# Will this change to a Trainium2 kernel pass its check?

The kernel runs 3 model parts in a row (sdxl, openelm, qwen317) on the 8 cores of one Trainium2 chip. It is written with Tile and Bass and kept as a source tree under src/, which a build step joins into one file. The check builds it, runs it in the instruction-level simulator with the race detector on, and compares the outputs with a reference. The source before the change passes.

## The change

~~~diff
--- a/src/common/linear.py
+++ b/src/common/linear.py
@@ -1,5 +1,6 @@
 def chain(nc, out, pairs, first=True):
     pairs = list(pairs)
     for n, (lhsT, rhs) in enumerate(pairs):
-        nc.tensor.matmul(out, lhsT, rhs, start=first and n == 0, stop=n == len(pairs) - 1)
+        made = nc.tensor.matmul(out, lhsT, rhs, start=first and n == 0, stop=n == len(pairs) - 1)
+    return made
 
--- a/src/common/mlp.py
+++ b/src/common/mlp.py
@@ -23,7 +23,4 @@
         chain(k.nc, ps[:], ((lhs(mt), rhs(c, mt)) for mt in range(mts)))
         k.copy(engines[c % len(engines)], out, ps[:])
         yield
-def run(work):
-    for _ in work:
-        pass
 
--- /dev/null
+++ b/src/common/pipeline.py
@@ -0,0 +1,45 @@
+from src.common.core import ALU, P
+from src.common.linear import chain
+class Sems:
+    def __init__(self, k):
+        self.pe, self.act, self.dve = (k.tc.alloc_semaphore(f"pipeline_{n}") for n in ("pe", "act", "dve"))
+def hidden(k, banks, reads, hid, tokens, kts, rhs, weight, mts, act, acts, bias=None):
+    nc, sems, n_mt, depth = k.nc, k.sems, len(mts), len(k.arena.banks[banks])
+    ps = [k.bank(banks, [P, tokens]) for _ in range(depth)]
+    columns = [k.tile("vectors")] if bias else []
+    done = {(sems.pe, 2 * n_mt): reads, (sems.act, n_mt): [*acts, *columns, *ps], (sems.dve, n_mt): [hid, *acts, *columns, *ps]}
+    with k.tc.tile_critical(name="mlp_hidden", done=done):
+        for i in range(2 * n_mt):
+            which, mt = divmod(i, n_mt)
+            bank, cols = ps[i % depth], slice(mts[mt], mts[mt] + P)
+            if i >= depth:
+                last = i - depth
+                nc.tensor.wait_ge(*((sems.act, last + 1) if last < n_mt else (sems.dve, last - n_mt + 1)))
+            chain(nc, bank[:], ((weight(which, n, cols), rhs(n)) for n in range(kts))).then_inc(sems.pe, 1)
+            engine = (nc.scalar, nc.vector)[which]
+            engine.wait_ge(sems.pe, i + 1)
+            if which == 0:
+                kw = {} if bias is None else {"bias": bias[0][:, mt : mt + 1]}
+                nc.scalar.activation(acts[mt][:], bank[:], act, **kw).then_inc(sems.act, 1)
+                continue
+            nc.vector.wait_ge(sems.act, mt + 1)
+            if bias is None:
+                made = nc.vector.tensor_mul(hid[:, mt, :], bank[:], acts[mt][:])
+            else:
+                made = nc.vector.scalar_tensor_tensor(out=hid[:, mt, :], in0=bank[:], scalar=bias[1][:, mt : mt + 1], in1=acts[mt][:], op0=ALU.add, op1=ALU.mult)
+            made.then_inc(sems.dve, 1)
+def down(k, banks, reads, part, outs, lhs, rhs, mts, cols):
+    nc, sems, depth = k.nc, k.sems, len(k.arena.banks[banks])
+    ps = [k.bank(banks, [P, cols]) for _ in range(depth)]
+    half = len(outs) // 2
+    done = {(sems.pe, len(outs)): reads, (sems.act, len(outs) - half): [part, *ps[0::2]], (sems.dve, half): [part, *ps[1::2]]}
+    with k.tc.tile_critical(name="mlp_down", done=done):
+        for c, out in enumerate(outs):
+            bank = ps[c % depth]
+            if c >= depth:
+                nc.tensor.wait_ge((sems.act, sems.dve)[c % 2], (c - depth) // 2 + 1)
+            chain(nc, bank[:], ((lhs(mt), rhs(c, mt)) for mt in range(mts))).then_inc(sems.pe, 1)
+            (nc.scalar, nc.vector)[c % 2].wait_ge(sems.pe, c + 1)
+            copy = (nc.scalar.copy, nc.vector.tensor_copy)[c % 2]
+            copy(out, bank[:]).then_inc((sems.act, sems.dve)[c % 2], 1)
+
--- a/src/openelm/ffn.py
+++ b/src/openelm/ffn.py
@@ -1,15 +1,28 @@
-from src.common import mlp
+from src.common import mlp, pipeline
 from src.common.core import ACT, P
 from src.common.linear import chain
 from src.openelm import config as cfg
-def work(k, half, banks):
+def parts(k, half):
     hT, hid, part = k.tile("o_h2T_all"), k.tile(f"o_hid{half}"), k.tile(f"o_part{half}")
     rhs = lambda n: hT[:, :, 32 * n + 16 * half : 32 * n + 16 * half + 16]
     weight = lambda i, n, cols: k.tile(f"o_w{('gate', 'up')[i]}{n % 4 // 2}")[:, n % 2, n // 4, cols]
     down = lambda c, mt: k.tile(f"o_wdown{c // 2}")[:, mt, cfg.PIECE * (c % 2) : cfg.PIECE * (c % 2 + 1)]
     acts = [k.tile(f"o_act{n}") for n in range(4)]
-    yield from mlp.hidden(k, banks, hid, P, cfg.KT, rhs, weight, cfg.MTS, ACT.Silu, acts)
-    yield from mlp.down(k, banks, [part[:, j, :] for j in range(4)], lambda mt: hid[:, mt, :], down, 4, cfg.PIECE)
+    first = (hid, P, cfg.KT, rhs, weight, cfg.MTS, ACT.Silu, acts)
+    return first, ([part[:, j, :] for j in range(4)], lambda mt: hid[:, mt, :], down, 4, cfg.PIECE)
+def critical(k, half, banks):
+    first, second = parts(k, half)
+    tiles = lambda *names: [k.tile(n) for n in names]
+    pipeline.hidden(k, banks, tiles("o_h2T_all", "o_wgate0", "o_wgate1", "o_wup0", "o_wup1"), *first)
+    pipeline.down(k, banks, tiles(f"o_hid{half}", "o_wdown0", "o_wdown1"), k.tile(f"o_part{half}"), *second)
+    send_parts(k, half)
+def background(k, half, banks):
+    first, second = parts(k, half)
+    yield from mlp.hidden(k, banks, *first)
+    yield from mlp.down(k, banks, *second)
+    send_parts(k, half)
+def send_parts(k, half):
+    part = k.tile(f"o_part{half}")
     k.exchange.scatter(f"o_part_all{half}", part[:], "R (S q) j c -> S (j q) R c", dst=k.tile(f"o_part_all{half}")[0:64, :, :], hold="arrived" if half == 0 else None)
 def total(k, half, group):
     ps, got = k.bank(group, [P, cfg.PIECE]), k.tile(f"o_part_all{half}")
--- a/src/qwen317/ffn.py
+++ b/src/qwen317/ffn.py
@@ -1,4 +1,4 @@
-from src.common import mlp
+from src.common import pipeline
 from src.common.core import ACT, P
 from src.common.linear import chain
 from src.qwen317 import config as cfg
@@ -9,13 +9,11 @@
     hT, hid, part = k.tile("q_hT_all"), k.tile("q_hid"), k.tile("q_part")
     rhs = lambda n: hT[:, :, 16 * n : 16 * n + 16]
     acts = [k.tile(f"q_act{n}") for n in range(6)]
-    work = mlp.hidden(k, "mm", hid, P, cfg.KT, rhs, lambda i, n, cols: weight(k, i, n, cols), cfg.MTS, ACT.Silu, acts)
     meanwhile()
-    mlp.run(work)
-    ps = [k.bank("mm", [P, 512]) for _ in range(4)]
-    for c in range(4):
-        chain(k.nc, ps[c][:], ((hid[:, mt, :], k.tile(f"q_wdown{c // 2}")[:, mt, c % 2 * 512 : c % 2 * 512 + 512]) for mt in range(6)))
-        k.copy("av"[c % 2], part[:, c, :], ps[c][:])
+    reads = [hT, *(k.tile(f"q_w{n}{j}") for n in ("gate", "up") for j in range(6))]
+    pipeline.hidden(k, "mm", reads, hid, P, cfg.KT, rhs, lambda i, n, cols: weight(k, i, n, cols), cfg.MTS, ACT.Silu, acts)
+    down = lambda c, mt: k.tile(f"q_wdown{c // 2}")[:, mt, c % 2 * 512 : c % 2 * 512 + 512]
+    pipeline.down(k, "mm", [hid, k.tile("q_wdown0"), k.tile("q_wdown1")], part, [part[:, c, :] for c in range(4)], lambda mt: hid[:, mt, :], down, len(cfg.MTS), 512)
     src = part[:].rearrange("p c n -> p (c n)").rearrange("p (j n) -> p j n", n=cfg.PIECE)
     k.exchange.scatter("q_part_all", src, "R (S q) j c -> S (j q) R c")
 def finish(k):
--- a/src/schedule.py
+++ b/src/schedule.py
@@ -2,8 +2,8 @@
 from src.common.arena import Arena
 from src.common.core import Core
 from src.common.exchange import Exchange
-from src.common.mlp import run
 from src.common.order import Filler, warm
+from src.common.pipeline import Sems
 from src.common.stages import AT
 from src.common.stream import Stream
 from src.openelm import attn as o_attn
@@ -80,9 +80,7 @@
     k.arena.set_banks(tr=(0, 1), mm=(4, 5, 2, 3), wide=(6,), stat=(7,), warm=(7,))
     y1 = ffn.begin(k, 1, "wide")
     warm(k, 12)
-    run(ffn.hidden(k, 1, "mm"))
-    run(ffn.down(k, 1, "mm"))
-    ffn.send_parts(k, 1)
+    ffn.critical(k, 1, "mm")
     resume(k, "s_red1")
     k.arena.set_banks(tr=(0, 1), mm=(2, 3, 6), bg=(4, 5), wide=(6, 3), acc=(7,), stat=(7,), warm=(7,))
     k.filler.add(ffn.background(k, 0, "bg"))
@@ -111,10 +109,10 @@
     k.exchange.open(["o_part_all0", "o_part_all1", "q_hT_all", "s_part_all0", "s_y_all1"], held=2)
     ffn.send_out(k, 1)
     k.exchange.zero(LAST)
-    run(o_ffn.work(k, 0, "mm"))
+    o_ffn.critical(k, 0, "mm")
     ffn.send_parts(k, 0)
     k.stream.gate(k.exchange.sent)
-    k.filler.add(o_ffn.work(k, 1, "bg"))
+    k.filler.add(o_ffn.background(k, 1, "bg"))
     k.filler.take(8)
     at(k, "o_red0")
     o_ffn.total(k, 0, "wide")
@@ -144,7 +142,7 @@
         k.arena = Arena(sbuf, psum, REGIONS + o_plan.REGIONS + q_plan.REGIONS)
         loads = {**load.weights(k), **o_load.weights(k), **q_load.weights(k)}
         k.stream = Stream(k, [(name, loads[name]) for name in LOADS])
-        k.exchange, k.filler = Exchange(k), Filler()
+        k.exchange, k.filler, k.sems = Exchange(k), Filler(), Sems(k)
         sdxl(k)
         openelm(k)
         qwen(k)
--- a/src/sdxl/ffn.py
+++ b/src/sdxl/ffn.py
@@ -1,4 +1,4 @@
-from src.common import mlp
+from src.common import mlp, pipeline
 from src.common.core import ACT, BF16, P
 from src.common.linear import chain
 from src.common.norms import layer_norm_pair
@@ -22,18 +22,23 @@
         k.nc.vector.tensor_mul(view(tmp[:]), turn[:, :, :, par, :], view(gain))
         k.nc.vector.tensor_add(own[:], tmp[:], bias)
         k.exchange.gather(f"s_h3T_all{par}", own[:].rearrange("p k n -> p (k n)"), "R p c -> S p R c", hold="arrived" if par == 1 else None)
-def hidden(k, par, banks):
+def hidden(k, par):
     hT, hid, bias = k.tile(f"s_h3T_all{par}"), k.tile(f"s_hid{par}"), (column(k, "sdxl_b_gate"), column(k, "sdxl_b_up"))
     rhs = lambda n: hT[:, :, n * 32 : (n + 1) * 32].rearrange("p r (h q) -> p h r q", h=2)
     weight = lambda i, n, cols: k.tile(f"s_w{('gate', 'up')[i]}{n % 2}")[:, n // 2, cols]
     acts = [k.tile(f"s_act{n}") for n in range(5)]
-    yield from mlp.hidden(k, banks, hid, 256, cfg.KT, rhs, weight, range(0, cfg.HID, P), ACT.Gelu_apprx_tanh, acts, bias)
-def down(k, par, banks):
+    return hid, 256, cfg.KT, rhs, weight, range(0, cfg.HID, P), ACT.Gelu_apprx_tanh, acts, bias
+def down(k, par, half):
     hid, part = k.tile(f"s_hid{par}"), k.tile(f"s_part{par}")
+    lhs = lambda mt: hid[:, mt, half * P : (half + 1) * P]
+    rhs = lambda c, mt: k.tile(f"s_wdown{c // 2}")[:, mt, c % 2 * 320 : c % 2 * 320 + 320]
+    return [part[:, j, half, :] for j in range(4)], lhs, rhs, cfg.HT, cfg.QUARTER
+def critical(k, par, banks):
+    tiles = lambda *names: [k.tile(n) for n in names]
+    pipeline.hidden(k, banks, tiles(f"s_h3T_all{par}", "s_wgate0", "s_wgate1", "s_wup0", "s_wup1"), *hidden(k, par))
     for half in range(2):
-        lhs = lambda mt: hid[:, mt, half * P : (half + 1) * P]
-        rhs = lambda c, mt: k.tile(f"s_wdown{c // 2}")[:, mt, c % 2 * 320 : c % 2 * 320 + 320]
-        yield from mlp.down(k, banks, [part[:, j, half, :] for j in range(4)], lhs, rhs, cfg.HT, cfg.QUARTER)
+        pipeline.down(k, banks, tiles(f"s_hid{par}", "s_wdown0", "s_wdown1"), k.tile(f"s_part{par}"), *down(k, par, half))
+    send_parts(k, par)
 def send_parts(k, par):
     part = k.tile(f"s_part{par}")
     k.exchange.scatter(f"s_part_all{par}", part[:].rearrange("p j h c -> p (j h) c"), "R (S q) a c -> S (a q) R c", hold="arrived" if par == 1 else None)
@@ -58,6 +63,7 @@
             at = 32 * j4 + 16 * half
             k.nc.sync.dma_start(out=rows[par, half, :, :, j4 * 320 : (j4 + 1) * 320], in_=every[at : at + 16, :, :])
 def background(k, par, banks):
-    yield from hidden(k, par, banks)
-    yield from down(k, par, banks)
+    yield from mlp.hidden(k, banks, *hidden(k, par))
+    for half in range(2):
+        yield from mlp.down(k, banks, *down(k, par, half))
 
~~~

## Review

The change replaces generator matmul work with tile_critical sections that use hand-placed semaphores. What do the pages under docs/ state about tile_critical, about the done argument and about the reset of a semaphore between sections?

~~~text
$ grep -rnE 'tile_critical|alloc_semaphore|done' docs
(library or docs, not printed)
~~~

docs/trainium-docs/programming-models/02-tile.md lines 118 to 173 hold rules for sections, with a statement that counts start from section entry. Which exact conditions does that page place on done and on accesses inside a body?

~~~text
$ cat -n docs/trainium-docs/programming-models/02-tile.md | sed -n '114,176p'
(library or docs, not printed)
~~~

The section page says that with done= the values of listed semaphores count from entry, that listed tiles must be finished at their value, and that the order of a body's instructions among themselves is left to the kernel. What does src/common/mlp.py before the change do about banks, engines and tiles that the new sections take over?

~~~text
$ cat -n src/common/mlp.py | sed -n '1,32p'
1	from src.common.core import ALU, P
2	from src.common.linear import chain
3	def hidden(k, banks, hid, tokens, kts, rhs, weight, mts, act, acts, bias=None):
4	    nc = k.nc
5	    for mt, at in enumerate(mts):
6	        gate, kw = k.bank(banks, [P, tokens]), {}
7	        chain(nc, gate[:], ((weight(0, n, slice(at, at + P)), rhs(n)) for n in range(kts)))
8	        if bias is not None:
9	            kw["bias"] = bias[0][:, mt : mt + 1]
10	        nc.scalar.activation(acts[mt][:], gate[:], act, **kw)
11	        yield
12	    for mt, at in enumerate(mts):
13	        up = k.bank(banks, [P, tokens])
14	        chain(nc, up[:], ((weight(1, n, slice(at, at + P)), rhs(n)) for n in range(kts)))
15	        if bias is None:
16	            nc.vector.tensor_mul(hid[:, mt, :], up[:], acts[mt][:])
17	        else:
18	            nc.vector.scalar_tensor_tensor(out=hid[:, mt, :], in0=up[:], scalar=bias[1][:, mt : mt + 1], in1=acts[mt][:], op0=ALU.add, op1=ALU.mult)
19	        yield
20	def down(k, banks, outs, lhs, rhs, mts, cols, engines="av"):
21	    for c, out in enumerate(outs):
22	        ps = k.bank(banks, [P, cols])
23	        chain(k.nc, ps[:], ((lhs(mt), rhs(c, mt)) for mt in range(mts)))
24	        k.copy(engines[c % len(engines)], out, ps[:])
25	        yield
26	def run(work):
27	    for _ in work:
28	        pass
~~~

Which set_banks calls and which fillers stand around lines 80 to 150 of src/schedule.py, where the changed calls lie?

~~~text
$ cat -n src/schedule.py | sed -n '80,155p'
80	    k.arena.set_banks(tr=(0, 1), mm=(4, 5, 2, 3), wide=(6,), stat=(7,), warm=(7,))
81	    y1 = ffn.begin(k, 1, "wide")
82	    warm(k, 12)
83	    run(ffn.hidden(k, 1, "mm"))
84	    run(ffn.down(k, 1, "mm"))
85	    ffn.send_parts(k, 1)
86	    resume(k, "s_red1")
87	    k.arena.set_banks(tr=(0, 1), mm=(2, 3, 6), bg=(4, 5), wide=(6, 3), acc=(7,), stat=(7,), warm=(7,))
88	    k.filler.add(ffn.background(k, 0, "bg"))
89	    k.filler.take(4)
90	    warm(k, 8)
91	    ffn.reduce(k, 1, y1)
92	def openelm(k):
93	    k.exchange.open(["o_kvT_all", "o_h2T_all"], held=2)
94	    k.arena.now = AT["o_in"]
95	    o_load.pad(k)
96	    k.stream.pump()
97	    k.nc.gpsimd.memset(k.tile("o_V")[:, :, :, 64:65], 1.0)
98	    o_inputs.run(k)
99	    at(k, "o_qkv")
100	    o_qkv.run(k)
101	    at(k, "o_kv")
102	    o_qkv.share_kv(k)
103	    resume(k, "o_attn")
104	    k.exchange.zero(["s_y_all1"])
105	    o_attn.attend(k)
106	    at(k, "o_wo")
107	    o_attn.project(k)
108	    k.filler.drain()
109	    warm(k, 14)
110	    resume(k, "o_ffn0")
111	    k.exchange.open(["o_part_all0", "o_part_all1", "q_hT_all", "s_part_all0", "s_y_all1"], held=2)
112	    ffn.send_out(k, 1)
113	    k.exchange.zero(LAST)
114	    run(o_ffn.work(k, 0, "mm"))
115	    ffn.send_parts(k, 0)
116	    k.stream.gate(k.exchange.sent)
117	    k.filler.add(o_ffn.work(k, 1, "bg"))
118	    k.filler.take(8)
119	    at(k, "o_red0")
120	    o_ffn.total(k, 0, "wide")
121	    at(k, "q_in")
122	    q_inputs.run(k)
123	    q_inputs.residual(k)
124	    ffn.reduce(k, 0, ffn.begin(k, 0, "wide"))
125	    k.filler.drain()
126	    k.exchange.open(["q_part_all", *LAST], held=0)
127	def qwen(k):
128	    resume(k, "q_ffn")
129	    k.arena.set_banks(tr=(0, 1), mm=(2, 3, 6, 7), bg=(4, 5), wide=(0, 1), warm=(4,))
130	    q_ffn.run(k, lambda: (ffn.send_out(k, 0), k.exchange.to_first("o_y_all0", k.tile("o_y0")[:])))
131	    o_ffn.total(k, 1, "bg")
132	    warm(k, 18)
133	    k.exchange.to_first("o_y_all1", k.tile("o_y1")[:])
134	    for par in (1, 0):
135	        ffn.store(k, par)
136	    o_ffn.store(k, 0)
137	    at(k, "q_out")
138	    q_ffn.finish(k)
139	    q_ffn.store(k)
140	    o_ffn.store(k, 1)
141	def run_all(tc, ins, outs):
142	    k = Core(tc, ins, outs)
143	    with tc.sbuf_pool(name="arena", bufs=1) as sbuf, tc.psum_pool(name="banks", bufs=1) as psum, tc.manual_schedule():
144	        k.arena = Arena(sbuf, psum, REGIONS + o_plan.REGIONS + q_plan.REGIONS)
145	        loads = {**load.weights(k), **o_load.weights(k), **q_load.weights(k)}
146	        k.stream = Stream(k, [(name, loads[name]) for name in LOADS])
147	        k.exchange, k.filler = Exchange(k), Filler()
148	        sdxl(k)
149	        openelm(k)
150	        qwen(k)
151	        k.exchange.close()
~~~

Hazards named: first, down pairs semaphores by chunk parity while banks rotate by depth, and src/schedule.py line 87 gives mm three banks; second, ps[0::2] in done; third, the vectors tile for bias; fourth, counts shared by sections; fifth, send order. Which lines set or hold the banks?

~~~text
$ grep -rnE 'set_banks|\.banks|def bank|psum|Sems|k\.sems' src
src/schedule.py:49:    k.arena.set_banks(tr=(0, 1, 6, 7), warm=(5,))
src/schedule.py:55:    k.arena.set_banks(tr=(0, 1), mm=(2, 3, 4, 5), acc=(6, 7), stat=(7,), row=(2, 3, 4, 5), wide_row=(2, 4), warm=(6,))
src/schedule.py:80:    k.arena.set_banks(tr=(0, 1), mm=(4, 5, 2, 3), wide=(6,), stat=(7,), warm=(7,))
src/schedule.py:87:    k.arena.set_banks(tr=(0, 1), mm=(2, 3, 6), bg=(4, 5), wide=(6, 3), acc=(7,), stat=(7,), warm=(7,))
src/schedule.py:129:    k.arena.set_banks(tr=(0, 1), mm=(2, 3, 6, 7), bg=(4, 5), wide=(0, 1), warm=(4,))
src/schedule.py:143:    with tc.sbuf_pool(name="arena", bufs=1) as sbuf, tc.psum_pool(name="banks", bufs=1) as psum, tc.manual_schedule():
src/schedule.py:144:        k.arena = Arena(sbuf, psum, REGIONS + o_plan.REGIONS + q_plan.REGIONS)
src/common/arena.py:40:    def __init__(self, sbuf, psum, regions):
src/common/arena.py:41:        self.sbuf, self.psum, self.regions, self.now, self.serial = sbuf, psum, pack(regions), 0, 0
src/common/arena.py:42:        self.banks, self.turn = {}, {}
src/common/arena.py:49:    def set_banks(self, **groups):
src/common/arena.py:50:        self.banks, self.turn = groups, dict.fromkeys(groups, 0)
src/common/arena.py:51:    def bank(self, group, shape, dtype=mybir.dt.float32):
src/common/arena.py:52:        choice = self.banks[group]
src/common/arena.py:56:        return self.psum.tile(list(shape), dtype, name=f"{group}_{self.serial}", offset=first * BANK_BYTES)
src/common/core.py:17:    def bank(self, group, shape, dtype=F32):
~~~

The grep over src/ lists five set_banks calls, and none lies between lines 87 and 129 of src/schedule.py, so the OpenELM call at line 114 runs with mm as banks 2, 3 and 6. Where are the vectors tile, the column helper, PIECE, MTS, HT and QUARTER defined or used?

~~~text
$ grep -rnE '"vectors"|def column|PIECE =|MTS =|HT =|KT =|QUARTER =|HID =|PIECE, |sdxl_b_gate|sdxl_b_up' src
src/sdxl/config.py:7:KT = WIDTH // 128
src/sdxl/config.py:8:SRC_KT = SRC_WIDTH // 128
src/sdxl/config.py:9:HID = HIDDEN // 8
src/sdxl/config.py:10:HT = HID // 128
src/sdxl/config.py:14:QUARTER = WIDTH // 4
src/sdxl/config.py:22:    "sdxl_w_gate": (None, ALL), "sdxl_b_gate": (ALL,), "sdxl_w_up": (None, ALL), "sdxl_b_up": (ALL,),
src/sdxl/plan.py:15:    region("vectors", [66], F32, "s_attn", "q_in"),
src/sdxl/ffn.py:26:    hT, hid, bias = k.tile(f"s_h3T_all{par}"), k.tile(f"s_hid{par}"), (column(k, "sdxl_b_gate"), column(k, "sdxl_b_up"))
src/sdxl/load.py:12:def columns(k):
src/qwen317/config.py:3:KT = WIDTH // 128
src/qwen317/config.py:4:HID = HIDDEN // 8
src/qwen317/config.py:5:MTS = range(0, HID, 128)
src/qwen317/config.py:6:PIECE = WIDTH // 8
src/common/vectors.py:4:    ("sdxl_g_c", 10), ("sdxl_b_c", 10), ("sdxl_g_m", 10), ("sdxl_b_m", 10), ("sdxl_b_gate", 5), ("sdxl_b_up", 5),
src/common/vectors.py:18:    k.nc.scalar.copy(k.tile("vectors")[:], ps[:])
src/common/vectors.py:19:def column(k, name):
src/common/vectors.py:23:            return k.tile("vectors")[:, at : at + n]
src/openelm/config.py:5:KT = WIDTH // 128
src/openelm/config.py:6:PIECE = WIDTH // 4
src/openelm/config.py:7:HID = HIDDEN // 8
src/openelm/config.py:8:MTS = [0, 128, 256, 320]
src/openelm/load.py:65:        rows = slice(j * cfg.PIECE, (j + 1) * cfg.PIECE)
~~~

vectors is in src/sdxl/plan.py line 15 and is what column returns; the same search showed src/openelm/config.py lines 6 and 8 with PIECE and four MTS entries. How does src/common/arena.py rotate the banks and place bytes?

~~~text
$ cat -n src/common/arena.py | sed -n '1,60p'
1	from concourse import mybir
2	from src.common.stages import ORDER
3	SBUF_BYTES = 191 * 1024
4	BANKS = 8
5	BANK_BYTES = 2048
6	SIZES = {mybir.dt.float32: 4, mybir.dt.bfloat16: 2}
7	class Region:
8	    def __init__(self, name, shape, dtype, first, last, load=None):
9	        self.name, self.shape, self.dtype, self.first, self.last, self.offset = name, shape, dtype, first, last, None
10	        self.load = first if load is None else load
11	        size = SIZES[dtype]
12	        for n in shape[1:]:
13	            size *= n
14	        self.bytes = -(-size // 32) * 32
15	    def meets(self, other):
16	        return self.first <= other.last and other.first <= self.last
17	WEIGHTS = [(1, 1), (1, 0.5), (0.5, 0.5), (2, 1), (1, 2), (0, 1), (1, 0), (0.25, 0.5), (0.5, 1)]
18	def pack(regions, capacity=SBUF_BYTES):
19	    for n, (a, b) in enumerate(WEIGHTS):
20	        try:
21	            return place(sorted(regions, key=lambda r: -(r.bytes**a) * (r.last - r.first + 1) ** b), capacity)
22	        except MemoryError as e:
23	            if n == len(WEIGHTS) - 1:
24	                raise e
25	def place(regions, capacity):
26	    placed = []
27	    for r in regions:
28	        busy = sorted((o.offset, o.offset + o.bytes) for o in placed if o.meets(r))
29	        at = 0
30	        for lo, hi in busy:
31	            if at + r.bytes <= lo:
32	                break
33	            at = max(at, hi)
34	        if at + r.bytes > capacity:
35	            raise MemoryError(f"no room for {r.name} ({r.bytes} bytes, stages {r.first} to {r.last}) at {at}")
36	        r.offset = at
37	        placed.append(r)
38	    return {r.name: r for r in regions}
39	class Arena:
40	    def __init__(self, sbuf, psum, regions):
41	        self.sbuf, self.psum, self.regions, self.now, self.serial = sbuf, psum, pack(regions), 0, 0
42	        self.banks, self.turn = {}, {}
43	    def check(self, name):
44	        r = self.regions[name]
45	        assert r.first <= self.now <= r.last, f"{name} is planned for {ORDER[r.first]} to {ORDER[r.last]}, not {ORDER[self.now]}"
46	    def tile(self, name):
47	        r = self.regions[name]
48	        return self.sbuf.tile(list(r.shape), r.dtype, name=name, offset=r.offset)
49	    def set_banks(self, **groups):
50	        self.banks, self.turn = groups, dict.fromkeys(groups, 0)
51	    def bank(self, group, shape, dtype=mybir.dt.float32):
52	        choice = self.banks[group]
53	        first = choice[self.turn[group] % len(choice)]
54	        self.turn[group] += 1
55	        self.serial += 1
56	        return self.psum.tile(list(shape), dtype, name=f"{group}_{self.serial}", offset=first * BANK_BYTES)
~~~

Bank tiles rotate by a turn per group (src/common/arena.py lines 52 to 56). Which tiles does the OpenELM code before the change read and write in its hidden and down work, and who sends and reads them after?

~~~text
$ cat -n src/openelm/ffn.py | sed -n '1,45p'
1	from src.common import mlp
2	from src.common.core import ACT, P
3	from src.common.linear import chain
4	from src.openelm import config as cfg
5	def work(k, half, banks):
6	    hT, hid, part = k.tile("o_h2T_all"), k.tile(f"o_hid{half}"), k.tile(f"o_part{half}")
7	    rhs = lambda n: hT[:, :, 32 * n + 16 * half : 32 * n + 16 * half + 16]
8	    weight = lambda i, n, cols: k.tile(f"o_w{('gate', 'up')[i]}{n % 4 // 2}")[:, n % 2, n // 4, cols]
9	    down = lambda c, mt: k.tile(f"o_wdown{c // 2}")[:, mt, cfg.PIECE * (c % 2) : cfg.PIECE * (c % 2 + 1)]
10	    acts = [k.tile(f"o_act{n}") for n in range(4)]
11	    yield from mlp.hidden(k, banks, hid, P, cfg.KT, rhs, weight, cfg.MTS, ACT.Silu, acts)
12	    yield from mlp.down(k, banks, [part[:, j, :] for j in range(4)], lambda mt: hid[:, mt, :], down, 4, cfg.PIECE)
13	    k.exchange.scatter(f"o_part_all{half}", part[:], "R (S q) j c -> S (j q) R c", dst=k.tile(f"o_part_all{half}")[0:64, :, :], hold="arrived" if half == 0 else None)
14	def total(k, half, group):
15	    ps, got = k.bank(group, [P, cfg.PIECE]), k.tile(f"o_part_all{half}")
16	    chain(k.nc, ps[:], ((k.tile("o_halves")[0:64, half, :], got[0:64, r, :]) for r in range(8)))
17	    k.nc.vector.tensor_add(k.tile(f"o_y{half}")[:], ps[:], k.tile("o_x1")[:])
18	def store(k, half):
19	    every, rows = k.tile(f"o_y_all{half}"), k.outs[1].rearrange("(h s q) n -> h q s n", h=2, s=8)
20	    for j in range(4):
21	        at = 32 * j + 16 * half
22	        k.nc.sync.dma_start(out=rows[half, :, :, j * cfg.PIECE : (j + 1) * cfg.PIECE], in_=every[at : at + 16, :, :])
~~~

Which tiles does the weight helper of src/qwen317/ffn.py name, and do they match the reads list q_wgate and q_wup of the change?

~~~text
$ cat -n src/qwen317/ffn.py | sed -n '1,40p'
1	from src.common import mlp
2	from src.common.core import ACT, P
3	from src.common.linear import chain
4	from src.qwen317 import config as cfg
5	def weight(k, which, n, cols):
6	    j, m = (n % 4, n // 4) if n < 12 else (4, n - 12) if n < 15 else (5, 0)
7	    return k.tile(f"q_w{('gate', 'up')[which]}{j}")[:, m, cols]
8	def run(k, meanwhile):
9	    hT, hid, part = k.tile("q_hT_all"), k.tile("q_hid"), k.tile("q_part")
10	    rhs = lambda n: hT[:, :, 16 * n : 16 * n + 16]
11	    acts = [k.tile(f"q_act{n}") for n in range(6)]
12	    work = mlp.hidden(k, "mm", hid, P, cfg.KT, rhs, lambda i, n, cols: weight(k, i, n, cols), cfg.MTS, ACT.Silu, acts)
13	    meanwhile()
14	    mlp.run(work)
15	    ps = [k.bank("mm", [P, 512]) for _ in range(4)]
16	    for c in range(4):
17	        chain(k.nc, ps[c][:], ((hid[:, mt, :], k.tile(f"q_wdown{c // 2}")[:, mt, c % 2 * 512 : c % 2 * 512 + 512]) for mt in range(6)))
18	        k.copy("av"[c % 2], part[:, c, :], ps[c][:])
19	    src = part[:].rearrange("p c n -> p (c n)").rearrange("p (j n) -> p j n", n=cfg.PIECE)
20	    k.exchange.scatter("q_part_all", src, "R (S q) j c -> S (j q) R c")
21	def finish(k):
22	    nc, got, y = k.nc, k.tile("q_part_all"), k.tile("q_y")
23	    ps = k.bank("wide", [P, cfg.PIECE])
24	    chain(nc, ps[:], ((k.ident[:], got[:, r, :]) for r in range(8)))
25	    nc.vector.tensor_add(y[:], ps[:], k.tile("q_x")[:])
26	    k.exchange.to_first("q_y_all", y[:])
27	def store(k):
28	    every, rows = k.tile("q_y_all"), k.outs[2].rearrange("(s q) n -> q s n", s=8)
29	    for j in range(8):
30	        engine = (k.nc.sync, k.nc.scalar, k.nc.gpsimd)[j % 3]
31	        engine.dma_start(out=rows[:, :, j * cfg.PIECE : (j + 1) * cfg.PIECE], in_=every[16 * j : 16 * j + 16, :, :])
~~~

The Qwen tiles match the lists of the change. What do the docs say the detector accepts as order?

~~~text
$ grep -rnE '[Rr]ace detector|race detection|PsumBankConflict|PSUM_COLLISION|RaceCondition' docs
(library or docs, not printed)
~~~

The docs search pointed to docs/trainium-docs/memories/02-psum.md lines 189 and 206. Does the page make two engines unordered on one bank a report even when times do not overlap?

~~~text
$ cat -n docs/trainium-docs/memories/02-psum.md | sed -n '186,210p'
(library or docs, not printed)
~~~

The page at docs/trainium-docs/memories/02-psum.md line 206 says that accesses of two engines to one bank and quadrant with nothing ordering them are reported, and names no condition on times. Does the check on the changed kernel report the ACT read of the reused bank in the OpenELM down section?

## Verdict

1. The change puts the hidden and down work on mm into tile_critical sections. The down of src/common/mlp.py lines 20-25 left the order of each bank's reuse to Tile; between the instructions of a body Tile adds no waits.
2. Bank wait, fires: src/schedule.py line 87 sets mm=(2, 3, 6), and the next set_banks is line 129, so o_ffn.critical, in place of the call at line 114, has depth 3. src/openelm/ffn.py line 12 gives four outs. At c=3, PE reuses ps[0]; 3 % 2 = 1 picks sems.dve, count (3-3)//2+1 = 1. That proves DVE's copy of c=1. The reader of ps[0] was c=0 on ACT, signalling sems.act. In the body DVE's c=1 has a wait for PE and none for ACT, so nothing orders ACT's read before PE's write.
3. done, also wrong: ps[0] is listed under sems.act only, although DVE copies c=3 from it.
4. SDXL (line 80) and Qwen (line 129) have four banks for four outs, so PE's bank wait in down is not reached there.
5. hidden is sound: it picks ACT or DVE by the reader's index, also at depth 3.
6. Lists: column returns vectors (src/common/vectors.py line 23), which is listed; Qwen's weight tiles match. Shared counts of semaphores listed in done start at section entry by the documentation. The diff leaves SBUF regions alone; scatter still follows its section.
7. Step 2 weighs most: a data race on the PSUM bank.

Forecast: data race.

## The check

~~~text
tile_stack_sdxl_openelm_qwen317.py: 37 modules, 1467 lines
E   concourse.bass_interp.WorkerRaceCondition: Worker process crashed during simulation: 1 (exit code 1), 2 (exit code 1), 3 (exit code 1), 4 (exit code 1), 5 (exit code 1), 6 (exit code 1), 7 (exit code 1), 8 (exit code 1)
E   Worker 1 raised bass_rust.PsumBankConflict: PSUM bank conflict (core 0): PE WRITE(mm_150_2430) and the earlier Activation READ(mm_150_2430) both use PSUM bank 2, partitions 0-31, and nothing orders them: the earlier instruction is Activation instruction #89 and engine PE is only synchronized with Activation instructions through #88. Two engines may not access one 2048-byte PSUM bank within the same 32-partition quadrant at the same time, reads included and whether or not their bytes overlap (here partitions 0-127 on Activation and 0-127 on PE): the bank is one single-ported RAM per partition and the hardware does not arbitrate. On trn2 the NEFF runs to completion and NRT reports TRAINIUM_NC_ERROR_TYPE_PSUM_COLLISION (NRT_EXEC_COMPLETED_WITH_ERR, code 1004), a colliding read can return corrupted data and a colliding Activation or DVE write is mostly dropped; measured for every pairing of a PE write, an Activation read or write and a DVE read or write in one block, clean across quadrants and across banks. Order the two with a semaphore wait, or put them on different banks. (neuron-
E   Prior Instruction I-2440 : ACT TensorCopy wait:S[stream3]>=352 out=[dt.bfloat16@o_part0_2296_set:[[1536, 128], [1, 384]]] in=[dt.float32@mm_150_2430_set:[[384, 128], [1, 384]]]  update:S[pipeline_act]++1 layer=timed_kernel
E   Current Instruction I-2454 :  PE Matmult wait:S[pipeline_dve]>=14 out=[dt.float32@mm_150_2430_set:[[384, 128], [1, 384]]] in=[dt.bfloat16@o_wdown1_1659_set+384:[[3072, 128], [1, 384]], dt.bfloat16@o_hid0_2295_set:[[512, 128], [1, 128]]] start_tensor_calc=True stop_tensor_calc=False tile_size=(128, 128) tile_position=(0, 0)  layer=timed_kernel
E   Prior READ AP: PhysicalAccessPattern(ap=[[384, 128], [1, 384]], offset=0, dtype=dt.float32, dynamic_ap_info=None, memref='mm_150_2430', memsetref='mm_150_2430_set', shape_register=None, bass_ap=None)
E   Current WRITE AP: PhysicalAccessPattern(ap=[[384, 128], [1, 384]], offset=0, dtype=dt.float32, dynamic_ap_info=None, memref='mm_150_2430', memsetref='mm_150_2430_set', shape_register=None, bass_ap=None)
E   Prior Instruction Traceback:
E     File "test_sim_stack_sdxl_openelm_qwen317.py", line 1161, in test_tile_stack_sdxl_openelm_qwen317
E       _rtest()
E     File "test_sim_stack_sdxl_openelm_qwen317.py", line 867, in test_tile_stack_sdxl_openelm_qwen317
E       _ret = tile_stack_sdxl_openelm_qwen317_kernel(tc, ins, outs)
E     File "src/main.py:8, in tile_stack_sdxl_openelm_qwen317_kernel
E       schedule__run_all(tc, ins, outs)
E     File "src/schedule.py:147, in schedule__run_all
E       schedule__openelm(k)
E     File "src/schedule.py:112, in schedule__openelm
E       openelm_ffn__critical(k, 0, "mm")
E     File "src/openelm/ffn.py:17, in openelm_ffn__critical
E       common_pipeline__down(k, banks, tiles(f"o_hid{half}", "o_wdown0", "o_wdown1"), k.tile(f"o_part{half}"), *second)
E     File "src/common/pipeline.py:44, in common_pipeline__down
E       copy(out, bank[:]).then_inc((sems.act, sems.dve)[c % 2], 1)
E   Current Instruction Traceback:
E     File "test_sim_stack_sdxl_openelm_qwen317.py", line 1161, in test_tile_stack_sdxl_openelm_qwen317
E       _rtest()
E     File "test_sim_stack_sdxl_openelm_qwen317.py", line 867, in test_tile_stack_sdxl_openelm_qwen317
E       _ret = tile_stack_sdxl_openelm_qwen317_kernel(tc, ins, outs)
E     File "src/main.py:8, in tile_stack_sdxl_openelm_qwen317_kernel
E       schedule__run_all(tc, ins, outs)
E     File "src/schedule.py:147, in schedule__run_all
E       schedule__openelm(k)
E     File "src/schedule.py:112, in schedule__openelm
E       openelm_ffn__critical(k, 0, "mm")
E     File "src/openelm/ffn.py:17, in openelm_ffn__critical
E       common_pipeline__down(k, banks, tiles(f"o_hid{half}", "o_wdown0", "o_wdown1"), k.tile(f"o_part{half}"), *second)
E     File "src/common/pipeline.py:41, in common_pipeline__down
E       common_linear__chain(nc, bank[:], ((lhs(mt), rhs(c, mt)) for mt in range(mts))).then_inc(sems.pe, 1)
E     File "src/common/linear.py:4, in common_linear__chain
E       made = nc.tensor.matmul(out, lhsT, rhs, start=first and n == 0, stop=n == len(pairs) - 1)
E   (The other workers' errors are in this exception's `raised`, and on stderr.)
1 failed
~~~

## Finding the cause

The check reports a PsumBankConflict between the PE write and the earlier ACT read of mm_150_2430, and PE waits on pipeline_dve before that write, as expected. At which lines of src/common/pipeline.py do the wait and the done lists of down stand in the changed source?

~~~text
$ cat -n src/common/pipeline.py | sed -n '30,45p'
30	            made.then_inc(sems.dve, 1)
31	def down(k, banks, reads, part, outs, lhs, rhs, mts, cols):
32	    nc, sems, depth = k.nc, k.sems, len(k.arena.banks[banks])
33	    ps = [k.bank(banks, [P, cols]) for _ in range(depth)]
34	    half = len(outs) // 2
35	    done = {(sems.pe, len(outs)): reads, (sems.act, len(outs) - half): [part, *ps[0::2]], (sems.dve, half): [part, *ps[1::2]]}
36	    with k.tc.tile_critical(name="mlp_down", done=done):
37	        for c, out in enumerate(outs):
38	            bank = ps[c % depth]
39	            if c >= depth:
40	                nc.tensor.wait_ge((sems.act, sems.dve)[c % 2], (c - depth) // 2 + 1)
41	            chain(nc, bank[:], ((lhs(mt), rhs(c, mt)) for mt in range(mts))).then_inc(sems.pe, 1)
42	            (nc.scalar, nc.vector)[c % 2].wait_ge(sems.pe, c + 1)
43	            copy = (nc.scalar.copy, nc.vector.tensor_copy)[c % 2]
44	            copy(out, bank[:]).then_inc((sems.act, sems.dve)[c % 2], 1)
~~~

The read showed the wait at src/common/pipeline.py line 40, keyed on the new chunk c, and the done lists at line 35, split by bank index. Where banks are reused, both match the readers at an even depth; at depth 3 with four chunks they do not. Does the check pass once the wait is keyed on the previous reader of the bank and every bank is listed under both counts?

The message names PE writing mm_150_2430 in PSUM bank 2 after the ACT read I-2440, with PE waiting on pipeline_dve only. In src/common/pipeline.py line 40, added by the change, the semaphore is chosen by the parity of c, the new chunk, instead of the chunk that last used the bank. OpenELM runs with mm=(2, 3, 6) from src/schedule.py, so depth is 3. Chunk 3 takes ps[0], read by chunk 0 on ACT, but 3 % 2 selects sems.dve with count 1, the DVE copy of chunk 1. Nothing orders the ACT read before the write. Line 35 has the same parity slip: it lists ps[0] under sems.act only, although DVE reads it for chunk 3, so the value listed for ps[0] does not show that DVE's read has finished.

~~~diff
--- a/src/common/pipeline.py
+++ b/src/common/pipeline.py
@@ -32,12 +32,13 @@
     nc, sems, depth = k.nc, k.sems, len(k.arena.banks[banks])
     ps = [k.bank(banks, [P, cols]) for _ in range(depth)]
     half = len(outs) // 2
-    done = {(sems.pe, len(outs)): reads, (sems.act, len(outs) - half): [part, *ps[0::2]], (sems.dve, half): [part, *ps[1::2]]}
+    done = {(sems.pe, len(outs)): reads, (sems.act, len(outs) - half): [part, *ps], (sems.dve, half): [part, *ps]}
     with k.tc.tile_critical(name="mlp_down", done=done):
         for c, out in enumerate(outs):
             bank = ps[c % depth]
             if c >= depth:
-                nc.tensor.wait_ge((sems.act, sems.dve)[c % 2], (c - depth) // 2 + 1)
+                last = c - depth
+                nc.tensor.wait_ge((sems.act, sems.dve)[last % 2], last // 2 + 1)
             chain(nc, bank[:], ((lhs(mt), rhs(c, mt)) for mt in range(mts))).then_inc(sems.pe, 1)
             (nc.scalar, nc.vector)[c % 2].wait_ge(sems.pe, c + 1)
             copy = (nc.scalar.copy, nc.vector.tensor_copy)[c % 2]
~~~

The kernel likely passes: at depth 3, chunk 3 waits for sems.act at count 1, the read of chunk 0, and later users of each bank wait for both engines. With four banks the wait inside down stays unused. Activation table placement and semaphore supply did not stop the run before this point.

~~~text
tile_stack_sdxl_openelm_qwen317.py: 37 modules, 1468 lines
Relative error of output 0 in the simulator: 5.029e-03
Relative error of output 1 in the simulator: 6.229e-03
Relative error of output 2 in the simulator: 7.345e-03
1 passed
~~~

The fix was run again with one part left out at a time (lines of the changed kernel):
- src/common/pipeline.py:35: not needed, the check passes without it.
- src/common/pipeline.py:40: needed, the last part left.

What is left of the fix, which passes:

~~~diff
--- a/src/common/pipeline.py
+++ b/src/common/pipeline.py
@@ -37,7 +37,8 @@
         for c, out in enumerate(outs):
             bank = ps[c % depth]
             if c >= depth:
-                nc.tensor.wait_ge((sems.act, sems.dve)[c % 2], (c - depth) // 2 + 1)
+                last = c - depth
+                nc.tensor.wait_ge((sems.act, sems.dve)[last % 2], last // 2 + 1)
             chain(nc, bank[:], ((lhs(mt), rhs(c, mt)) for mt in range(mts))).then_inc(sems.pe, 1)
             (nc.scalar, nc.vector)[c % 2].wait_ge(sems.pe, c + 1)
             copy = (nc.scalar.copy, nc.vector.tensor_copy)[c % 2]
~~~

## Why

In the OpenELM section of half 0, mm has three banks, so in down of src/common/pipeline.py chunk 3 reuses the bank of chunk 0, which ACT copied out. Line 40 chose the semaphore by the parity of the new chunk, so PE waited on pipeline_dve and nothing ordered its write after ACT's read: PsumBankConflict on mm_150_2430 in PSUM bank 2. With the semaphore chosen by the parity of chunk c - depth and the same count, the check passed, also with this edit alone; the longer done lists of line 35 were not needed. In these runs, reusing a bank in down failed where PE's wait named another engine's semaphore and nothing else ordered the write after the bank's last reader, and held where PE's write was ordered after that reader.

Read before the verdict: docs/trainium-docs/programming-models/02-tile.md:114-176, src/common/mlp.py:1-32, src/schedule.py:80-155, src/common/arena.py:1-60, src/openelm/ffn.py:1-45, src/qwen317/ffn.py:1-40, docs/trainium-docs/memories/02-psum.md:186-210.
